# Will this change to a Trainium2 kernel pass its check?

The kernel runs 3 model parts in a row (tinyllama, hgrn, minicpm2) on the 8 cores of one Trainium2 chip. It is written with Tile and Bass and kept as a source tree under src/, which a build step joins into one file. The check builds it, runs it in the instruction-level simulator with the race detector on, and compares the outputs with a reference. The source before the change passes.

## The change

~~~diff
--- a/src/common/boxes.py
+++ b/src/common/boxes.py
@@ -30,6 +30,9 @@
         spare, busy = self.wide[0][(self.turn[0] + 1) % 2], self.wide[1][(self.turn[1] + 1) % 2]
         flat += [spare[0:HALF, 0:n], busy[0:HALF, n // 2 : n + n // 2]]
         return [x.rearrange("p (r f) -> p r f", r=CORES) for x in flat]
+    def spare(self, c):
+        n = CORES * 2 * WIDTH
+        return self.hid[:, c * n : (c + 1) * n].rearrange("p (r j t) -> p r j t", r=CORES, j=2)
     def hidden(self, first, tiles):
         lo, n = first * CORES * WIDTH, tiles * CORES * WIDTH
         return self.hid[:, lo : lo + n].rearrange("p (r i t) -> p r i t", r=CORES, i=tiles)
--- a/src/common/glu.py
+++ b/src/common/glu.py
@@ -15,31 +15,32 @@
             self.banks = [self.kit.bank("acc", [P, 2, t]) for _ in self.tiles]
             self.factors.sums()
         lo, hi = len(self.feed) * n // parts, len(self.feed) * (n + 1) // parts
-        for ps, (first, m) in zip(self.banks, self.tiles):
-            for at, (k, rows, x) in enumerate(self.feed[lo:hi], lo):
+        for ps, first in zip(self.banks, self.tiles):
+            for at, (k, x) in enumerate(self.feed[lo:hi], lo):
                 for half, w in enumerate(self.weights):
-                    nc.tensor.matmul(ps[0:m, half, :], w.at(k, first, m, rows), x, start=at == half == 0, stop=at == len(self.feed) - 1, skip_group_check=True)
+                    done = nc.tensor.matmul(ps[:, half, :], w.at(k, first, P), x, start=at == half == 0, stop=at == len(self.feed) - 1, skip_group_check=True)
         if n == 0:
             self.factors.spread()
+        return done
     def settle(self):
         for i, ps in enumerate(self.banks):
             self.leave(i, ps)
     def tile(self, i):
-        nc, (lo, m), t = self.kit.nc, self.tiles[i], self.hid.shape[-1]
+        nc, lo, t = self.kit.nc, self.tiles[i], self.hid.shape[-1]
         if i == 0:
             self.factors.sums()
         ps = self.kit.bank("acc", [P, 2, t])
         for half, w in enumerate(self.weights):
-            accumulate(nc, ps[0:m, half, :], [(w.at(k, lo, m, rows), x) for k, rows, x in self.feed])
+            accumulate(nc, ps[:, half, :], [(w.at(k, lo, P), x) for k, x in self.feed])
         if i == 0:
             self.factors.spread()
         self.leave(i, ps)
     def leave(self, i, ps):
-        nc, m, t = self.kit.nc, self.tiles[i][1], self.hid.shape[-1]
+        nc, t = self.kit.nc, self.hid.shape[-1]
         both, act = self.kit.glu_work(i)
-        nc.vector.tensor_mul(both[0:m], ps[0:m], self.factors.out[0:m].unsqueeze(1).to_broadcast([m, 2, t]))
-        nc.scalar.activation(act[0:m], both[0:m, 0, :], ACT.Silu)
-        nc.vector.tensor_mul(self.hid[0:m, i, :], act[0:m], both[0:m, 1, :])
+        nc.vector.tensor_mul(both[:], ps[:], self.factors.out[:].unsqueeze(1).to_broadcast([P, 2, t]))
+        nc.scalar.activation(act[:], both[:, 0, :], ACT.Silu)
+        nc.vector.tensor_mul(self.hid[:, i, :], act[:], both[:, 1, :])
         if self.box is not None and i % 2:
             self.kit.line.gather(self.box[:, :, i - 1 : i + 1, :], self.hid[:, i - 1 : i + 1, :])
 class Parts:
@@ -51,7 +52,7 @@
         ps = self.kit.bank("acc", [P, 2, self.hid.shape[-1]])
         for j in range(2):
             col = (2 * s + j) * P
-            self.last = accumulate(self.kit.nc, ps[:, j, :], [(self.w.at(i, col, P, m), self.hid[0:m, i, :]) for i, (_, m) in enumerate(self.tiles)])
+            self.last = accumulate(self.kit.nc, ps[:, j, :], [(self.w.at(i, col, P), self.hid[:, i, :]) for i in range(len(self.tiles))])
         self.evac.copy(self.part[:, s], ps[:])
 def close(kit, got, x1, out):
     nc = kit.nc
@@ -73,11 +74,10 @@
             self.ps = self.kit.bank("acc", [P, 2, t])
         for r in range(self.box.shape[1]):
             for i in range(first, min(first + 2, last)):
-                m = self.tiles[i][1]
                 for j in range(2):
                     begin, end = first == r == i == j == 0, r == self.box.shape[1] - 1 and i == last - 1
-                    lhsT = self.w.at(r * last + i, j * P, P, m)
-                    done = nc.tensor.matmul(self.ps[:, j, :], lhsT, self.box[0:m, r, i, :], start=begin, stop=end, skip_group_check=True)
+                    lhsT = self.w.at(r * last + i, j * P, P)
+                    done = nc.tensor.matmul(self.ps[:, j, :], lhsT, self.box[:, r, i, :], start=begin, stop=end, skip_group_check=True)
                     self.arrived.setdefault(first // 2, done)
     def leave(self):
         self.kit.nc.vector.tensor_add(self.out, self.ps[:], self.x1)
--- a/src/common/weights.py
+++ b/src/common/weights.py
@@ -12,9 +12,9 @@
         self.ranges = part_sizes(k, parts)
         self.tiles = tiles or [kit.take(f"{name}.{i}") for i in range(parts)]
         self.place = {kk: (i, kk - a) for i, (a, b) in enumerate(self.ranges) for kk in range(a, b)}
-    def at(self, k, lo, n, p=P):
+    def at(self, k, lo, n):
         i, kk = self.place[k]
-        return self.tiles[i][0:p, kk, lo : lo + n]
+        return self.tiles[i][:, kk, lo : lo + n]
     def loads(self, *sources):
         out = []
         for tile, (a, b) in zip(self.tiles, self.ranges):
--- a/src/hgrn/config.py
+++ b/src/hgrn/config.py
@@ -6,7 +6,7 @@
 CH = 192
 CT = 96
 HID = 512
-HID_TILES = tuple((i * 128, 128) for i in range(4))
+HID_TILES = (0, 128, 256, 384)
 SHIFT = 1.5
 SHARDS = {
     "hgrn_w_y": (None, ALL),
--- a/src/hgrn/ffn.py
+++ b/src/hgrn/ffn.py
@@ -14,7 +14,7 @@
     gx_all, ss_all = kit.kept["h_feed"][c]
     rstd, hid = kit.take(f"h_rstd{c}"), kit.take(f"h_hid{c}")
     factors = norms.Factors(kit, ss_all[0:OWNERS, :], kit.take(f"h_rstd_col{c}"), rstd, D)
-    feed = [(k, P, gx_all[:, k // 2, k % 2, :]) for k in range(KT)]
+    feed = [(k, gx_all[:, k // 2, k % 2, :]) for k in range(KT)]
     return glu.GateUp(kit, feed, kit.kept["h_w_gu"], HID_TILES, factors, hid, box(kit, c))
 def box(kit, c):
     return kit.boxes.hidden(c * len(HID_TILES), len(HID_TILES))
--- a/src/schedule.py
+++ b/src/schedule.py
@@ -80,22 +80,25 @@
     push(h_project.loads(kit) + h_oproj.loads(kit), after=down.last)
 def second_layer(kit):
     push = kit.stream.push
-    up = t_ffn.gate_up(kit, 1).steps()
-    steps.run(up[:3])
+    up = t_ffn.gate_up(kit, 1)
+    wave = up.wave_steps(4)
+    steps.run(wave[:1])
     mark = t_ffn.close(kit, 0)
     h_enter.send(kit, 0)
-    steps.run(up[3:4])
+    push(h_ffn.loads(kit), after=mark)
+    steps.run(wave[1:2])
     h_enter.send_sums(kit, 0)
-    push(h_ffn.loads(kit), after=mark)
-    steps.run(up[4:])
+    steps.run(wave[2:])
+    push(m_cache.key_loads(kit) + m_qkv.loads(kit) + h_ffn.down_loads(kit))
+    ahead = h_project.steps(kit, 0)
+    steps.run(ahead[:4])
     down = t_ffn.down(kit, 1)
     steps.run(down.steps())
     t_ffn.deal(kit, 1)
-    push(m_cache.key_loads(kit) + m_qkv.loads(kit) + h_ffn.down_loads(kit))
-    steps.run(h_project.steps(kit, 0))
+    steps.run(ahead[4:])
+    h_oproj.send(kit, 0)
     t_ffn.close(kit, 1)
     h_enter.send(kit, 1)
-    h_oproj.send(kit, 0)
     h_oproj.run(kit, 0)
     h_enter.send_sums(kit, 1)
     m_cache.turn_keys(kit, Evac(kit.nc), range(0, 3))
@@ -117,14 +120,12 @@
     push = kit.stream.push
     push(m_oproj.loads(kit) + m_ffn.loads(kit), after=m_qkv.run(kit))
     m_attention.scores(kit)
-    for c in range(COUNT):
-        for i in range(2):
-            done.store(c, i, toks[0][c], kit.outs[0])
+    for layer, out in enumerate(kit.outs[:2]):
+        for c in range(COUNT):
+            for i in range(2):
+                done.store(c, i, toks[layer][c], out)
     m_attention.mix(kit)
     m_oproj.run(kit)
-    for c in range(COUNT):
-        for i in range(2):
-            done.store(c, i, toks[1][c], kit.outs[1])
     m_ffn.run(kit)
     m_close.run(kit)
 
--- a/src/tinyllama/config.py
+++ b/src/tinyllama/config.py
@@ -5,7 +5,8 @@
 E = 64
 HID = 704
 OWN = 256
-HID_TILES = ((0, 128), (128, 128), (256, 128), (384, 128), (512, 128), (640, 64))
+HID_TILES = (0, 128, 256, 384, 512, HID - 128)
+REPEATED = 64
 TILES = 3
 SCALE = 0.125
 GU_PARTS = 4
--- a/src/tinyllama/ffn.py
+++ b/src/tinyllama/ffn.py
@@ -3,27 +3,29 @@
 from src.common.stream import Load
 from src.common.types import CORES, P
 from src.common.weights import Weights, rows, zipped
-from src.tinyllama.config import D, GU_PARTS, HID_TILES, KT
+from src.tinyllama.config import D, GU_PARTS, HID, HID_TILES, KT, REPEATED
 def loads(kit):
     kit.kept["t_w_gu"] = pair = [Weights(kit, f"t_w_{name}", KT, GU_PARTS) for name in ("gate", "up")]
     return zipped(*[w.loads((0, rows(kit.ins[f"tinyllama_w_{name}"]))) for w, name in zip(pair, ("gate", "up"))])
 def down_loads(kit):
     kit.kept["t_w_down"] = w = Weights(kit, "t_w_down", len(HID_TILES), len(HID_TILES))
-    src = kit.ins["tinyllama_w_down"]
-    return [Load(tile, ((tile[0:m, 0, :], src[lo : lo + m, :]),)) for tile, (lo, m) in zip(w.tiles, HID_TILES)]
+    src, last = kit.ins["tinyllama_w_down"], w.tiles[-1]
+    kit.nc.gpsimd.memset(last[0:REPEATED], 0.0)
+    loads = [Load(tile, ((tile[:, 0, :], src[lo : lo + P, :]),)) for tile, lo in zip(w.tiles, HID_TILES[:-1])]
+    return loads + [Load(last, ((last[REPEATED:P, 0, :], src[HID - P + REPEATED : HID, :]),))]
 def gate_up(kit, c):
     gx_all, ss_all = kit.kept["t_feed"][c]
     rstd, hid = kit.take(f"t_rstd{c}"), kit.take(f"t_hid{c}")
     factors = norms.Factors(kit, ss_all, kit.take(f"t_rstd_col{c}"), rstd, D)
-    feed = [(2 * r + j, P, gx_all[:, r, j, :]) for r in range(CORES) for j in range(2)]
+    feed = [(2 * r + j, gx_all[:, r, j, :]) for r in range(CORES) for j in range(2)]
     kit.kept.setdefault("t_hid", []).append(hid)
     return glu.GateUp(kit, feed, kit.kept["t_w_gu"], HID_TILES, factors, hid)
 def down(kit, c):
-    part = kit.kept["t_part"] = kit.take(f"t_part{c}")
+    part = kit.kept["t_part"] = kit.boxes.spare(c)
     return glu.Parts(kit, kit.kept["t_hid"][c], kit.kept["t_w_down"], HID_TILES, part, Evac(kit.nc))
 def deal(kit, c):
     got = kit.boxes.next(c)
-    kit.line.scatter(got, kit.kept.pop("t_part")[:])
+    kit.line.scatter(got, kit.kept.pop("t_part"))
     kit.kept.setdefault("t_got", []).append(got)
 def close(kit, c):
     y = kit.take(f"t_y{c}")
--- a/src/tinyllama/plan.py
+++ b/src/tinyllama/plan.py
@@ -1,7 +1,7 @@
 from src.common import weights
 from src.common.arena import Buf, each
 from src.common.chunks import HALF, HALVES, TOKENS, WIDTH
-from src.common.types import BF16, CORES, F32, P
+from src.common.types import BF16, F32, P
 from src.tinyllama.config import D, E, GU_PARTS, HEADS, HID, HID_TILES, KT, OWN, TILES
 PLAN = [
     *[Buf(f"t_x{j}", (P, D), BF16, "start", "start") for j in range(TILES)],
@@ -37,7 +37,6 @@
     *weights.bufs("t_w_gate", KT, HID, GU_PARTS, "start", "t_ffn1"),
     *weights.bufs("t_w_up", KT, HID, GU_PARTS, "start", "t_ffn1"),
     *weights.bufs("t_w_down", len(HID_TILES), D, len(HID_TILES), "start", "h_project"),
-    *each("t_part", (P, CORES, 2, WIDTH), BF16, "t_ffn", "h_project"),
     *each("t_hid", (P, len(HID_TILES), WIDTH), BF16, "t_ffn", "h_project"),
     *each("t_y", (P, 2, WIDTH), BF16, "t_ffn", "m_close"),
 ]
~~~

## Review

The diff makes wave_steps(4) in src/schedule.py replace steps() for the second gate-up chunk, and turns matmuls to full 128 rows in src/common/glu.py. This look asks how wave, wave_steps, settle and Parts use banks and weights before the change, and how many "acc" banks a wave holds at once.

~~~text
$ cat -n src/common/glu.py | sed -n '1,80p'
1	from src.common import norms
2	from src.common.matmul import accumulate
3	from src.common.types import ACT, P
4	class GateUp:
5	    def __init__(self, kit, feed, weights, tiles, factors, hid, box=None):
6	        self.kit, self.feed, self.weights, self.tiles, self.factors, self.hid = kit, feed, weights, tiles, factors, hid
7	        self.box = box
8	    def steps(self):
9	        return [lambda i=i: self.tile(i) for i in range(len(self.tiles))]
10	    def wave_steps(self, parts):
11	        return [*[lambda n=n: self.wave(n, parts) for n in range(parts)], self.settle]
12	    def wave(self, n, parts):
13	        nc, t = self.kit.nc, self.hid.shape[-1]
14	        if n == 0:
15	            self.banks = [self.kit.bank("acc", [P, 2, t]) for _ in self.tiles]
16	            self.factors.sums()
17	        lo, hi = len(self.feed) * n // parts, len(self.feed) * (n + 1) // parts
18	        for ps, (first, m) in zip(self.banks, self.tiles):
19	            for at, (k, rows, x) in enumerate(self.feed[lo:hi], lo):
20	                for half, w in enumerate(self.weights):
21	                    nc.tensor.matmul(ps[0:m, half, :], w.at(k, first, m, rows), x, start=at == half == 0, stop=at == len(self.feed) - 1, skip_group_check=True)
22	        if n == 0:
23	            self.factors.spread()
24	    def settle(self):
25	        for i, ps in enumerate(self.banks):
26	            self.leave(i, ps)
27	    def tile(self, i):
28	        nc, (lo, m), t = self.kit.nc, self.tiles[i], self.hid.shape[-1]
29	        if i == 0:
30	            self.factors.sums()
31	        ps = self.kit.bank("acc", [P, 2, t])
32	        for half, w in enumerate(self.weights):
33	            accumulate(nc, ps[0:m, half, :], [(w.at(k, lo, m, rows), x) for k, rows, x in self.feed])
34	        if i == 0:
35	            self.factors.spread()
36	        self.leave(i, ps)
37	    def leave(self, i, ps):
38	        nc, m, t = self.kit.nc, self.tiles[i][1], self.hid.shape[-1]
39	        both, act = self.kit.glu_work(i)
40	        nc.vector.tensor_mul(both[0:m], ps[0:m], self.factors.out[0:m].unsqueeze(1).to_broadcast([m, 2, t]))
41	        nc.scalar.activation(act[0:m], both[0:m, 0, :], ACT.Silu)
42	        nc.vector.tensor_mul(self.hid[0:m, i, :], act[0:m], both[0:m, 1, :])
43	        if self.box is not None and i % 2:
44	            self.kit.line.gather(self.box[:, :, i - 1 : i + 1, :], self.hid[:, i - 1 : i + 1, :])
45	class Parts:
46	    def __init__(self, kit, hid, w_down, tiles, part, evac):
47	        self.kit, self.hid, self.w, self.tiles, self.part, self.evac = kit, hid, w_down, tiles, part, evac
48	    def steps(self):
49	        return [lambda s=s: self.owner(s) for s in range(self.part.shape[1])]
50	    def owner(self, s):
51	        ps = self.kit.bank("acc", [P, 2, self.hid.shape[-1]])
52	        for j in range(2):
53	            col = (2 * s + j) * P
54	            self.last = accumulate(self.kit.nc, ps[:, j, :], [(self.w.at(i, col, P, m), self.hid[0:m, i, :]) for i, (_, m) in enumerate(self.tiles)])
55	        self.evac.copy(self.part[:, s], ps[:])
56	def close(kit, got, x1, out):
57	    nc = kit.nc
58	    ps = kit.bank("acc", list(x1.shape))
59	    for r in range(got.shape[1]):
60	        done = nc.tensor.matmul(ps[:].rearrange("p j t -> p (j t)"), kit.consts.ident[:], got[:, r].rearrange("p j t -> p (j t)"), start=r == 0, stop=r == got.shape[1] - 1)
61	    nc.vector.tensor_add(out, ps[:], x1)
62	    return done
63	class Down:
64	    def __init__(self, kit, box, w_down, tiles, x1, out):
65	        self.kit, self.box, self.w, self.tiles, self.x1, self.out = kit, box, w_down, tiles, x1, out
66	        self.arrived = {}
67	    def steps(self):
68	        pairs = range(0, len(self.tiles), 2)
69	        return [*[lambda i=i: self.pair(i) for i in pairs], self.leave]
70	    def pair(self, first):
71	        nc, t, last = self.kit.nc, self.out.shape[-1], len(self.tiles)
72	        if first == 0:
73	            self.ps = self.kit.bank("acc", [P, 2, t])
74	        for r in range(self.box.shape[1]):
75	            for i in range(first, min(first + 2, last)):
76	                m = self.tiles[i][1]
77	                for j in range(2):
78	                    begin, end = first == r == i == j == 0, r == self.box.shape[1] - 1 and i == last - 1
79	                    lhsT = self.w.at(r * last + i, j * P, P, m)
80	                    done = nc.tensor.matmul(self.ps[:, j, :], lhsT, self.box[0:m, r, i, :], start=begin, stop=end, skip_group_check=True)
~~~

Lines 11-26 show that wave takes one "acc" bank per tile at n == 0 and settle releases nothing until all parts ran; how many banks exist was not shown. This look asks where kit.bank, \"acc\" and Banks are set, who else takes banks, and who uses wave_steps.

~~~text
$ grep -rnE '[Bb]anks|def bank|\.bank\(|wave_steps|psum|PSUM' src
src/minicpm2/close.py:8:    ps = kit.bank("wide", [B, KT, P], dtype=BF16)
src/minicpm2/attention.py:7:    s = kit.bank("wide", [HEADS, 1024])
src/minicpm2/attention.py:14:    ps = kit.bank("tr", [P, POS_TILES + 1, HEADS], dtype=BF16)
src/minicpm2/attention.py:25:    ps = kit.bank("acc", [P, 3, HEADS])
src/minicpm2/ffn.py:27:    sums = kit.bank("acc", [B, 1])
src/minicpm2/ffn.py:31:    pair = [kit.bank("acc", [P, HID_TILES, B]) for _ in range(2)]
src/minicpm2/ffn.py:45:    ps = kit.bank("acc", [P, KT, B])
src/minicpm2/cache.py:20:        ps = kit.bank("tr", [P, POS_TILES, P], dtype=BF16)
src/minicpm2/qkv.py:32:    ps = kit.bank("acc", [B, 1])
src/minicpm2/qkv.py:39:    raw, turned = kit.take("m_raw"), kit.bank("acc", [P, G + 1, B])
src/minicpm2/qkv.py:40:    ps = kit.bank("acc", [P, G + 1, B])
src/minicpm2/qkv.py:60:    ps = kit.bank("acc", [B, E])
src/minicpm2/qkv.py:63:    rep = kit.bank("acc", [v_rep.shape[0], P])
src/minicpm2/oproj.py:12:    one = kit.bank("acc", [E, B * G])
src/minicpm2/oproj.py:15:    ps = kit.bank("acc", [P, KT, B])
src/minicpm2/oproj.py:24:    ps = kit.bank("acc", [P, KT, B])
src/schedule.py:3:from src.common.banks import Banks
src/schedule.py:34:    with tc.sbuf_pool(name="arena", bufs=1) as sbuf, tc.psum_pool(name="banks", bufs=1) as psum:
src/schedule.py:37:        kit = Kit(tc, tc.nc, ins, outs, arena, Banks(psum), Stream(tc), mail, Line(tc, mail.all()))
src/schedule.py:76:    steps.run(t_ffn.gate_up(kit, 0).wave_steps(4))
src/common/kit.py:13:    banks: object
src/common/kit.py:28:    def bank(self, ring, shape, **kw):
src/common/kit.py:29:        return self.banks.take(ring, shape, **kw)
src/common/outputs.py:11:        ps = self.kit.bank("tr", [HALF, HALVES, 2, P], dtype=BF16)
src/common/banks.py:4:class Banks:
src/common/consts.py:49:        ps = self.kit.bank("tr", [P, P], dtype=BF16)
src/common/rope.py:11:    ps = kit.bank("tr", [P, tiles, P], dtype=BF16)
src/common/rope.py:19:        turned = kit.bank("acc", [P, out.shape[-1]])
src/common/glu.py:10:    def wave_steps(self, parts):
src/common/glu.py:15:            self.banks = [self.kit.bank("acc", [P, 2, t]) for _ in self.tiles]
src/common/glu.py:18:        for ps, (first, m) in zip(self.banks, self.tiles):
src/common/glu.py:25:        for i, ps in enumerate(self.banks):
src/common/glu.py:31:        ps = self.kit.bank("acc", [P, 2, t])
src/common/glu.py:51:        ps = self.kit.bank("acc", [P, 2, self.hid.shape[-1]])
src/common/glu.py:58:    ps = kit.bank("acc", list(x1.shape))
src/common/glu.py:73:            self.ps = self.kit.bank("acc", [P, 2, t])
src/common/norms.py:17:    ps = kit.bank("tr", [1, row.shape[-1]])
src/common/norms.py:26:        ps = kit.bank("tr", [n, parts])
src/common/norms.py:36:    ps = kit.bank("tr", [P, parts * n])
src/tinyllama/attention.py:16:        s = kit.bank("acc", [P, n])
(52 lines in all)
~~~

The grep shows src/common/banks.py:4 as the class behind kit.bank, takers of the \"acc\" ring in several files, and a first wave at src/schedule.py:76. This look asks how many banks the \"acc\" ring has and how a bank is freed or reused when a seventh taker such as close arrives.

~~~text
$ cat -n src/common/banks.py | sed -n '1,40p'
1	from concourse import mybir
2	BANK_BYTES = 2048
3	RINGS = {"acc": (0, 1, 2, 3, 4, 5), "wide": (0, 2, 4), "tr": (6, 7)}
4	class Banks:
5	    def __init__(self, pool):
6	        self.pool, self.turn, self.count = pool, dict.fromkeys(RINGS, 0), 0
7	    def take(self, ring, shape, dtype=mybir.dt.float32):
8	        bank = RINGS[ring][self.turn[ring] % len(RINGS[ring])]
9	        self.turn[ring] += 1
10	        self.count += 1
11	        return self.pool.tile(list(shape), dtype, name=f"{ring}{self.count}", offset=bank * BANK_BYTES)
~~~

The first grep printed src/schedule.py:76 as the place where chunk 0 already runs its wave, and the diff edits the lines after it. This look asks which steps take \"acc\" banks between the first wave part and settle, and in what order the two layers call them.

~~~text
$ cat -n src/schedule.py | sed -n '28,107p'
28	from src.tinyllama import oproj as t_oproj
29	from src.tinyllama import plan as t_plan
30	from src.tinyllama import qkv as t_qkv
31	from src.tinyllama import vectors as t_vectors
32	def run(tc, ins, outs):
33	    plan = [*consts.PLAN, *workspace.PLAN, *boxes.PLAN, *outputs.PLAN, *t_plan.PLAN, *h_plan.PLAN, *m_plan.PLAN]
34	    with tc.sbuf_pool(name="arena", bufs=1) as sbuf, tc.psum_pool(name="banks", bufs=1) as psum:
35	        arena = Arena(sbuf, plan)
36	        mail = boxes.Boxes(arena)
37	        kit = Kit(tc, tc.nc, ins, outs, arena, Banks(psum), Stream(tc), mail, Line(tc, mail.all()))
38	        with tc.manual_schedule(engines={PE, POOL}):
39	            first_loads(kit)
40	            first_layer(kit)
41	            second_layer(kit)
42	            third_layer(kit)
43	def first_loads(kit):
44	    push = kit.stream.push
45	    push(t_embed.loads(kit))
46	    kit.start()
47	    t_embed.small_loads(kit)
48	    push(t_qkv.loads(kit))
49	    kit.find_core()
50	    push(t_oproj.loads(kit))
51	def first_layer(kit):
52	    push = kit.stream.push
53	    t_embed.run(kit)
54	    t_qkv.double_key(kit)
55	    t_qkv.run(kit)
56	    late = t_ffn.loads(kit)
57	    push(late[:6])
58	    t_vectors.add(kit)
59	    h_vectors.add(kit)
60	    m_setup.vectors(kit)
61	    t_attention.start(kit)
62	    t_attention.scores(kit, 0)
63	    t_attention.scores(kit, 1)
64	    t_attention.mix(kit, 0)
65	    t_attention.scores(kit, 2)
66	    t_attention.mix(kit, 1)
67	    t_oproj.send(kit, 0)
68	    t_attention.mix(kit, 2)
69	    t_oproj.send(kit, 1)
70	    kit.vectors.finish()
71	    h_project.biases(kit)
72	    m_setup.matrices(kit)
73	    for c in range(COUNT):
74	        mark = t_oproj.run(kit, c)
75	    push(late[6:] + t_ffn.down_loads(kit), after=mark)
76	    steps.run(t_ffn.gate_up(kit, 0).wave_steps(4))
77	    down = t_ffn.down(kit, 0)
78	    steps.run(down.steps())
79	    t_ffn.deal(kit, 0)
80	    push(h_project.loads(kit) + h_oproj.loads(kit), after=down.last)
81	def second_layer(kit):
82	    push = kit.stream.push
83	    up = t_ffn.gate_up(kit, 1).steps()
84	    steps.run(up[:3])
85	    mark = t_ffn.close(kit, 0)
86	    h_enter.send(kit, 0)
87	    steps.run(up[3:4])
88	    h_enter.send_sums(kit, 0)
89	    push(h_ffn.loads(kit), after=mark)
90	    steps.run(up[4:])
91	    down = t_ffn.down(kit, 1)
92	    steps.run(down.steps())
93	    t_ffn.deal(kit, 1)
94	    push(m_cache.key_loads(kit) + m_qkv.loads(kit) + h_ffn.down_loads(kit))
95	    steps.run(h_project.steps(kit, 0))
96	    t_ffn.close(kit, 1)
97	    h_enter.send(kit, 1)
98	    h_oproj.send(kit, 0)
99	    h_oproj.run(kit, 0)
100	    h_enter.send_sums(kit, 1)
101	    m_cache.turn_keys(kit, Evac(kit.nc), range(0, 3))
102	    steps.run(h_project.steps(kit, 1))
103	    h_oproj.send(kit, 1)
104	    push(m_cache.value_loads(kit), after=kit.kept["h_arrived"])
105	    steps.run(h_ffn.gate_up(kit, 0).steps())
106	    h_oproj.run(kit, 1)
107	    m_setup.blanks(kit)
~~~

src/common/banks.py:3-11 shows six \"acc\" banks placed at fixed offsets in rotation, and the diff of src/schedule.py puts t_ffn.close(kit, 0) inside the new wave, before settle. Since wave holds one bank per tile and HID_TILES has six, this look asks where the library's pool places a tile with offset= over a live one.

~~~text
$ grep -rnE 'offset: |offset=|def release|overlap|deadlock|Deadlock|released' lib/concourse/tile.py
(library or docs, not printed)
~~~

lib/concourse/tile.py lines 78, 93, 596, 751, 770, 772, 780, 2147, 2149 and 2724 matched, and none shows the placement by offset. This look asks which library file defines what a tile allocated over a live tile's bytes does.

~~~text
$ grep -rnE 'offset: int|offset=[a-z]|tile at (an|the same) offset|share bytes|overlapping tile|TileRelease|tile_release|after (its|it was) release|stale' lib/concourse
(library or docs, not printed)
~~~

The placement rule for a tile with offset= still lacks a line. This look asks whether the docs pages state when a tile over live bytes waits for, or invalidates, the older tile.

~~~text
$ grep -rnE 'offset=|overlap|[Dd]eadlock' docs
(library or docs, not printed)
~~~

The docs grep pointed to docs/trainium-docs/programming-models/02-tile.md lines 46-66 on tile offsets; the start says that overlapping tiles are allowed and that a tile's first write waits for tiles written earlier on the same bytes. This look asks what ends that wait.

~~~text
$ cat -n docs/trainium-docs/programming-models/02-tile.md | sed -n '27,72p'
(library or docs, not printed)
~~~

02-tile.md line 48 says that a first write waits for the last use of tiles written earlier on its bytes. The call t_ffn.close printed at src/schedule.py:85 is the next point: does it take an \"acc\" bank on the tensor engine, and for which data?

~~~text
$ cat -n src/tinyllama/ffn.py | sed -n '1,40p'
1	from src.common import glu, norms
2	from src.common.evac import Evac
3	from src.common.stream import Load
4	from src.common.types import CORES, P
5	from src.common.weights import Weights, rows, zipped
6	from src.tinyllama.config import D, GU_PARTS, HID_TILES, KT
7	def loads(kit):
8	    kit.kept["t_w_gu"] = pair = [Weights(kit, f"t_w_{name}", KT, GU_PARTS) for name in ("gate", "up")]
9	    return zipped(*[w.loads((0, rows(kit.ins[f"tinyllama_w_{name}"]))) for w, name in zip(pair, ("gate", "up"))])
10	def down_loads(kit):
11	    kit.kept["t_w_down"] = w = Weights(kit, "t_w_down", len(HID_TILES), len(HID_TILES))
12	    src = kit.ins["tinyllama_w_down"]
13	    return [Load(tile, ((tile[0:m, 0, :], src[lo : lo + m, :]),)) for tile, (lo, m) in zip(w.tiles, HID_TILES)]
14	def gate_up(kit, c):
15	    gx_all, ss_all = kit.kept["t_feed"][c]
16	    rstd, hid = kit.take(f"t_rstd{c}"), kit.take(f"t_hid{c}")
17	    factors = norms.Factors(kit, ss_all, kit.take(f"t_rstd_col{c}"), rstd, D)
18	    feed = [(2 * r + j, P, gx_all[:, r, j, :]) for r in range(CORES) for j in range(2)]
19	    kit.kept.setdefault("t_hid", []).append(hid)
20	    return glu.GateUp(kit, feed, kit.kept["t_w_gu"], HID_TILES, factors, hid)
21	def down(kit, c):
22	    part = kit.kept["t_part"] = kit.take(f"t_part{c}")
23	    return glu.Parts(kit, kit.kept["t_hid"][c], kit.kept["t_w_down"], HID_TILES, part, Evac(kit.nc))
24	def deal(kit, c):
25	    got = kit.boxes.next(c)
26	    kit.line.scatter(got, kit.kept.pop("t_part")[:])
27	    kit.kept.setdefault("t_got", []).append(got)
28	def close(kit, c):
29	    y = kit.take(f"t_y{c}")
30	    kit.kept.setdefault("t_y", []).append(y)
31	    return glu.close(kit, kit.kept["t_got"][c], kit.kept["t_x1"][c][:], y[:])
~~~

src/schedule.py:38 puts PE and POOL under manual_schedule, and its lines 84-87 run tile steps through steps.run around close, where the diff puts wave parts. This look asks whether steps.run calls the steps at once in list order, and which file sets Buf or tile bytes for the boxes that spare() uses.

~~~text
$ grep -rnE 'def run\(steps|def run\(|step\(\)|self\.hid\b.*=|Buf\("(wide|hid|box)|def manual_schedule|t_got|boxes\.(next|hidden)' src/common
src/common/steps.py:1:def run(steps):
src/common/steps.py:3:        step()
src/common/boxes.py:8:    Buf("hid_box", (P, CORES * HID_TILES * WIDTH), BF16, "start", "end"),
src/common/boxes.py:14:        self.hid = arena.take("hid_box")
src/common/boxes.py:35:        return self.hid[:, lo : lo + n].rearrange("p (r i t) -> p r i t", r=CORES, i=tiles)
src/common/glu.py:6:        self.kit, self.feed, self.weights, self.tiles, self.factors, self.hid = kit, feed, weights, tiles, factors, hid
src/common/glu.py:47:        self.kit, self.hid, self.w, self.tiles, self.part, self.evac = kit, hid, w_down, tiles, part, evac
~~~

src/common/steps.py:1-3 calls each step at once in order; src/common/boxes.py:8-14 keeps one hid_box from start to end, and src/tinyllama/ffn.py:28-31 passes the call to glu.close, which takes an \"acc\" bank. This look asks whether manual_schedule pins the tensor engine to program order.

~~~text
$ grep -rnE manual_schedule docs/trainium-docs/programming-models/02-tile.md
(library or docs, not printed)
~~~

src/common/boxes.py:8 and 35 show hid_box with HID_TILES widths but not its count. This look asks how many widths hid_box holds and which slices hidden and next use, since spare(c) of the diff takes bytes there.

~~~text
$ cat -n src/common/boxes.py | sed -n '1,36p'
1	from src.common.arena import Buf
2	from src.common.chunks import COUNT, HALF, WIDTH
3	from src.common.types import BF16, CORES, F32, P
4	HID_TILES = 8
5	PLAN = [
6	    *[Buf(f"box{c}{i}", (P, CORES * 2 * WIDTH), BF16, "start", "end") for c in range(COUNT) for i in range(2)],
7	    *[Buf(f"row_box{c}{i}", (CORES, WIDTH), F32, "start", "end") for c in range(COUNT) for i in range(2)],
8	    Buf("hid_box", (P, CORES * HID_TILES * WIDTH), BF16, "start", "end"),
9	]
10	class Boxes:
11	    def __init__(self, arena):
12	        self.wide = [[arena.take(f"box{c}{i}") for i in range(2)] for c in range(COUNT)]
13	        self.rows = [[arena.take(f"row_box{c}{i}") for i in range(2)] for c in range(COUNT)]
14	        self.hid = arena.take("hid_box")
15	        self.turn, self.row_turn = [0] * COUNT, [0] * COUNT
16	    def all(self):
17	        pairs = [box for kind in (self.wide, self.rows) for pair in kind for box in pair]
18	        return [box[:] for box in (*pairs, self.hid)]
19	    def next(self, c, width=WIDTH, parts=2):
20	        box = self.wide[c][self.turn[c] % 2]
21	        self.turn[c] += 1
22	        return box[:, 0 : CORES * parts * width].rearrange("p (r j t) -> p r j t", r=CORES, j=parts)
23	    def next_row(self, c):
24	        box = self.rows[c][self.row_turn[c] % 2]
25	        self.row_turn[c] += 1
26	        return box[:]
27	    def outputs(self):
28	        n = CORES * 2 * P
29	        flat = [self.hid[0:HALF, i * n : (i + 1) * n] for i in range(CORES * HID_TILES * WIDTH // n)]
30	        spare, busy = self.wide[0][(self.turn[0] + 1) % 2], self.wide[1][(self.turn[1] + 1) % 2]
31	        flat += [spare[0:HALF, 0:n], busy[0:HALF, n // 2 : n + n // 2]]
32	        return [x.rearrange("p (r f) -> p r f", r=CORES) for x in flat]
33	    def hidden(self, first, tiles):
34	        lo, n = first * CORES * WIDTH, tiles * CORES * WIDTH
35	        return self.hid[:, lo : lo + n].rearrange("p (r i t) -> p r i t", r=CORES, i=tiles)
~~~

02-tile.md:184 answers the order question: inside a manual_schedule region, listed engines keep written order and Tile still adds the waits that the data needs. boxes.py:4-8 gives hid_box eight tile widths. Working the banks: wave takes six of six, close takes a seventh. The ordering of remote writes into hid_box against spare(c) was not read. The check is to show whether the banks decide the outcome.

## Verdict

1. The change replaces steps() for chunk 1 in second_layer by wave_steps(4), with t_ffn.close(kit, 0) between wave[:1] and wave[1:2].
2. Before, tile (glu.py:27-36) took one "acc" bank, finished its sums and called leave at once, so close after up[:3] found earlier banks finished with.
3. Now wave 0 takes a bank for each of six HID_TILES (glu.py:15). "acc" has exactly six banks in rotation (banks.py:3-11). The norms takers that the grep printed use "tr". Close (ffn.py:28-31, glu.py:58) takes the seventh, 7 - 6 = 1, so the offset of the wave's first bank, for any starting turn.
4. Close's first matmul must wait for the last use of that older tile (02-tile.md:48). That use is in settle (glu.py:24-26, 40), which needs wave parts 1 to 3. Those are matmuls written after close (glu.py:21). PE keeps written order (schedule.py:38, 02-tile.md:184). Close waits for settle, and settle waits for matmuls behind close: a cycle.
5. Chunk 0 has no such taker between its parts (schedule.py:76).
6. spare(c) ends at 2 x 2 = 4 of eight hid_box widths (boxes.py:4-8), so it fits. Its order against remote gathers, the memset of the last down tile and the moved stores remain open, weighed below the bank cycle, which likely stops the build first.

Forecast: deadlock.

## The check

~~~text
tile_stack_tinyllama_hgrn_minicpm2.py: 46 modules, 1465 lines
E   concourse.bass_interp.DeadlockException: Deadlock detected!
E   Tile h_w_down.0_1454 (needed by I-3242, InstRemoteWaitInc from src/common/stream.py:17) is waiting for a slot of tag 'offset=123392 bytes=16384 bufs=1 align_bytes=32' of pool 'arena' (bufs=1); live tiles on the bytes of that tag's free slots: t_w_gate.1_435, t_w_gate.2_436.
E   Tile m_w_gate.0_2563 (needed by I-3257, InstRemoteWaitInc from src/common/stream.py:17) is waiting for a slot of tag 'offset=68608 bytes=11520 bufs=1 align_bytes=32' of pool 'arena' (bufs=1); live tiles on the bytes of that tag's free slots: h_w_o_1163, h_w_up.0_1259.
E   Tile m_w_o_2562 (needed by I-3252, InstRemoteWaitInc from src/common/stream.py:17) is waiting for a slot of tag 'offset=111936 bytes=9216 bufs=1 align_bytes=32' of pool 'arena' (bufs=1); live tiles on the bytes of that tag's free slots: h_w_yuf.0_1162.
E   Tile m_w_once_1453 (needed by I-3237, InstRemoteWaitInc from src/common/stream.py:17) is waiting for a slot of tag 'offset=100416 bytes=7680 bufs=1 align_bytes=32' of pool 'arena' (bufs=1); live tiles on the bytes of that tag's free slots: t_w_down.3_772, t_w_down.4_773, t_w_down.5_774.
E   Tile acc77_1241 (needed by I-1242, InstMatmult from src/common/glu.py:61) is waiting for a slot of tag 'offset=0 bytes=2048 bufs=1 align_bytes=32' of pool 'banks' (bufs=1); all of that tag's slots are held by acc69_1177.
E   Tile m_k_sb.0_1449 (needed by I-3217, InstRemoteWaitInc from src/common/stream.py:17) is waiting for a slot of tag 'offset=168960 bytes=3840 bufs=1 align_bytes=32' of pool 'arena' (bufs=1); live tiles on the bytes of that tag's free slots: t_rstd1_1174.
E   If the tiles on a line above must be live at the same time, raise bufs= for their tag or give some of them another tag.
E   If tiles on the same bytes must be live at the same time, give one of them other bytes, for example with offset= or a larger ring window.
Core 0 deadlocked waiting for tile slot h_w_down.0_1454 (space=SB, bytes=2097152, tag=Some("offset=123392 bytes=16384 bufs=1 align_bytes=32_arena_95")) in I-3242
Core 0 deadlocked waiting for tile slot m_w_gate.0_2563 (space=SB, bytes=1474560, tag=Some("offset=68608 bytes=11520 bufs=1 align_bytes=32_arena_95")) in I-3257
Core 0 deadlocked waiting for tile slot m_w_o_2562 (space=SB, bytes=1179648, tag=Some("offset=111936 bytes=9216 bufs=1 align_bytes=32_arena_95")) in I-3252
Core 0 deadlocked waiting for tile slot m_w_once_1453 (space=SB, bytes=983040, tag=Some("offset=100416 bytes=7680 bufs=1 align_bytes=32_arena_95")) in I-3237
Core 0 deadlocked waiting for tile slot acc77_1241 (space=PSUM, bytes=262144, tag=Some("offset=0 bytes=2048 bufs=1 align_bytes=32_banks_98")) in I-1242
Core 0 deadlocked waiting for tile slot m_k_sb.0_1449 (space=SB, bytes=491520, tag=Some("offset=168960 bytes=3840 bufs=1 align_bytes=32_arena_95")) in I-3217
(cores stuck: [0]; every core's waits and its program are in check.log)
1 failed
~~~

## Finding the cause

The message answers the bank question: acc77 of src/common/glu.py:61 waits for the slot held by acc69 at offset 0, and the other waiting tiles are needed at src/common/stream.py:17. This look asks which \"acc\" or \"tr\" banks the hgrn code takes, since steps between wave parts must take none that the wave holds.

~~~text
$ grep -rnE 'bank\(|glu\.|norms\.' src/hgrn
src/hgrn/project.py:17:    factors = norms.Factors(kit, ss_all[0:OWNERS, :], kit.take(f"h_rstd0_col{c}"), rstd, D)
src/hgrn/project.py:29:    ps = banks[m, i] = kit.bank("acc", [CT, factors.out.shape[-1]])
src/hgrn/enter.py:16:    norms.square_sums(kit, [sq[:, j, :] for j in range(2)], ss[:])
src/hgrn/ffn.py:16:    factors = norms.Factors(kit, ss_all[0:OWNERS, :], kit.take(f"h_rstd_col{c}"), rstd, D)
src/hgrn/ffn.py:18:    return glu.GateUp(kit, feed, kit.kept["h_w_gu"], HID_TILES, factors, hid, box(kit, c))
src/hgrn/ffn.py:24:    return glu.Down(kit, box(kit, c), kit.kept["h_w_down"], HID_TILES, kit.kept["h_x1"][c][:], y[:])
src/hgrn/oproj.py:20:    ps = kit.bank("acc", [P, 2, t])
src/hgrn/oproj.py:30:    norms.square_sums(kit, [sq[:, j, :] for j in range(2)], ss[:])
~~~

The first grep printed norms.py:17, 26 and 36 as takers of the \"tr\" ring, whose two banks could give close a place outside the wave. This look asks whether those takers finish with their banks within one call or keep one across steps.

~~~text
$ cat -n src/common/norms.py | sed -n '1,60p'
1	from src.common.types import ACT, ALU, P
2	EPS = 1e-6
3	def token_factors(kit, x, junks, out, width):
4	    nc = kit.nc
5	    for j, tile in enumerate(x):
6	        if j % 2 == 0:
7	            nc.scalar.activation(junks[0], tile[:], ACT.Square, accum_out=out[:, j : j + 1])
8	        else:
9	            nc.vector.scalar_tensor_tensor(junks[1], tile[:], 1.0, tile[:], ALU.mult, ALU.mult, accum_out=out[:, j : j + 1])
10	    finish(kit, out, out, 1.0 / width)
11	def finish(kit, out, sums, scale):
12	    nc = kit.nc
13	    nc.vector.tensor_scalar(out, sums, scale, EPS, ALU.mult, ALU.add)
14	    nc.gpsimd.tensor_tensor(out, out, kit.consts.minus_half[0 : out.shape[0]].to_broadcast(list(out.shape)), ALU.pow)
15	def square_sums(kit, squares, row):
16	    nc = kit.nc
17	    ps = kit.bank("tr", [1, row.shape[-1]])
18	    for i, sq in enumerate(squares):
19	        nc.tensor.matmul(ps[:], kit.consts.ones_col[0 : sq.shape[0], :], sq, start=i == 0, stop=i == len(squares) - 1)
20	    nc.vector.tensor_copy(row, ps[:])
21	class Factors:
22	    def __init__(self, kit, sums, col, out, width):
23	        self.kit, self.part_sums, self.col, self.out, self.width = kit, sums, col, out, width
24	    def sums(self):
25	        kit, (n, parts) = self.kit, self.col.shape
26	        ps = kit.bank("tr", [n, parts])
27	        for i in range(parts):
28	            lhsT = self.part_sums[:, i * n : (i + 1) * n]
29	            kit.nc.tensor.matmul(ps[:, i : i + 1], lhsT, kit.consts.ones_rows[0 : lhsT.shape[0], 0:1], start=True, stop=True)
30	        finish(kit, self.col, ps[:], 1.0 / self.width)
31	    def spread(self):
32	        spread(self.kit, self.col, self.out)
33	def spread(kit, col, out):
34	    nc = kit.nc
35	    n, parts = col.shape
36	    ps = kit.bank("tr", [P, parts * n])
37	    for i in range(parts):
38	        nc.tensor.matmul(ps[:, i * n : (i + 1) * n], col[:, i : i + 1].to_broadcast([n, P]), kit.consts.ident_f32[0:n, 0:n], start=True, stop=True)
39	    nc.scalar.copy(out, ps[:])
~~~

The norms takers fill and empty their \"tr\" bank inside one call (norms.py:15-39). In src/hgrn, project.py:29 stores an \"acc\" bank in a table, and the change splits h_project.steps around t_ffn.down. This look asks whether a bank survives from ahead[:4] to ahead[4:], past the \"acc\" takers of Parts.

~~~text
$ cat -n src/hgrn/project.py | sed -n '1,75p'
1	from src.common import norms
2	from src.common.matmul import accumulate
3	from src.common.types import ACT, ALU
4	from src.common.weights import Weights, rows
5	from src.hgrn.config import CH, CT, D, KT, OWNERS, SHIFT
6	def loads(kit):
7	    kit.kept["h_w_yuf"] = w = Weights(kit, "h_w_yuf", KT, 1)
8	    return w.loads(*[(i * CH, rows(kit.ins[f"hgrn_w_{name}"])) for i, name in enumerate("yuf")])
9	def biases(kit):
10	    half = kit.take("h_half_bias")
11	    c = kit.vectors.at["h_b_f"]
12	    kit.nc.vector.tensor_scalar(half[:], kit.vectors.cols[0:CT, c : c + 2], SHIFT, 0.5, ALU.add, ALU.mult)
13	    kit.kept["h_half_bias"] = half
14	def steps(kit, c):
15	    gy_all, ss_all = kit.kept["h_in"][c]
16	    rstd, mixT = kit.take(f"h_rstd0{c}"), kit.take(f"h_mixT{c}")
17	    factors = norms.Factors(kit, ss_all[0:OWNERS, :], kit.take(f"h_rstd0_col{c}"), rstd, D)
18	    kit.kept.setdefault("h_mixT", []).append(mixT)
19	    banks = {}
20	    out = []
21	    for m in range(2):
22	        out += [lambda m=m, i=i: group(kit, m, i, gy_all, factors, banks) for i in (2, 1, 0)]
23	        out.append(lambda m=m: scan(kit, c, m, [banks.pop((m, i)) for i in range(3)], rstd, mixT))
24	    return out
25	def group(kit, m, i, gy_all, factors, banks):
26	    w = kit.kept["h_w_yuf"]
27	    if m == 0 and i == 2:
28	        factors.sums()
29	    ps = banks[m, i] = kit.bank("acc", [CT, factors.out.shape[-1]])
30	    kit.kept["h_arrived"] = accumulate(kit.nc, ps[:], [(w.at(k, i * CH + m * CT, CT), gy_all[:, k // 2, k % 2, :]) for k in range(KT)])
31	    if m == 0 and i == 2:
32	        factors.spread()
33	def scan(kit, c, m, ps, rstd, mixT):
34	    nc = kit.nc
35	    pre, side, keep, lose, feed = (kit.arena.again(f"h_{name}{m}") for name in ("pre", "side", "keep", "lose", "feed"))
36	    trail = kit.take(f"h_trail{m}_{c}")
37	    for i in range(3):
38	        nc.vector.tensor_mul(pre[:, i, :], ps[i][:], rstd[0:CT])
39	    nc.scalar.activation(side[:, 0], pre[:, 0, :], ACT.Silu)
40	    nc.scalar.activation(keep[:, 0], pre[:, 2, :], ACT.Tanh, bias=kit.kept["h_half_bias"][:, m : m + 1], scale=0.5)
41	    nc.vector.tensor_scalar(lose[:, 0], keep[:, 0], -0.5, 0.5, ALU.mult, ALU.add)
42	    nc.vector.tensor_scalar(keep[:, 0], keep[:, 0], 0.5, 0.5, ALU.mult, ALU.add)
43	    nc.vector.scalar_tensor_tensor(feed[:, 0], pre[:, 1, :], kit.vectors.col("h_b_u", m, CT), lose[:, 0], ALU.add, ALU.mult)
44	    before = kit.kept.get(f"h_state{m}")
45	    start = 0.0 if before is None else before[:, 0, -1:]
46	    nc.vector.tensor_tensor_scan(trail[:, 0], keep[:, 0], feed[:, 0], start, ALU.mult, ALU.add)
47	    kit.kept[f"h_state{m}"] = trail
48	    nc.vector.tensor_mul(mixT[:, m, :], trail[:, 0], side[:, 0])
~~~

The arena lines of the message place tiles by byte offsets, and some of the plan entries in the diff end at \"t_ffn1\" and \"h_project\", so the ranges of the moved loads matter too. This look asks which buffers the plans keep over these stages.

~~~text
$ grep -rnE 't_ffn|h_project|h_enter|t_ffn1|"m_qkv"|WIDTH =|COUNT =' src
src/minicpm2/plan.py:8:    *weights.bufs("m_k_sb", B, POS_TILES * E, CACHE_PARTS, "h_project", "h_ffn"),
src/minicpm2/plan.py:12:    Buf("m_w_qkv", (P, KT, QKV), BF16, "h_ffn", "m_qkv"),
src/minicpm2/plan.py:17:    Buf("m_rot", (P, P), BF16, "start", "m_qkv"),
src/minicpm2/plan.py:21:    Buf("m_sq", (P, KT, B), BF16, "m_qkv", "m_ffn"),
src/minicpm2/plan.py:22:    Buf("m_xg", (P, KT, B), F32, "m_qkv", "m_qkv"),
src/minicpm2/plan.py:23:    Buf("m_h", (P, KT, B), BF16, "m_qkv", "m_qkv"),
src/minicpm2/plan.py:24:    Buf("m_rstd_col", (B, 1), F32, "m_qkv", "m_qkv"),
src/minicpm2/plan.py:25:    Buf("m_rstd", (P, B), F32, "m_qkv", "m_qkv"),
src/minicpm2/plan.py:26:    Buf("m_raw", (P, G + 1, B), BF16, "m_qkv", "m_qkv"),
src/minicpm2/plan.py:27:    Buf("m_v_new", (B, 2, E), BF16, "m_qkv", "m_attend"),
src/minicpm2/plan.py:28:    Buf("m_v_rep", (HEADS, P), BF16, "m_qkv", "m_attend"),
src/schedule.py:11:from src.hgrn import enter as h_enter
src/schedule.py:15:from src.hgrn import project as h_project
src/schedule.py:27:from src.tinyllama import ffn as t_ffn
src/schedule.py:56:    late = t_ffn.loads(kit)
src/schedule.py:71:    h_project.biases(kit)
src/schedule.py:75:    push(late[6:] + t_ffn.down_loads(kit), after=mark)
src/schedule.py:76:    steps.run(t_ffn.gate_up(kit, 0).wave_steps(4))
src/schedule.py:77:    down = t_ffn.down(kit, 0)
src/schedule.py:79:    t_ffn.deal(kit, 0)
src/schedule.py:80:    push(h_project.loads(kit) + h_oproj.loads(kit), after=down.last)
src/schedule.py:83:    up = t_ffn.gate_up(kit, 1)
src/schedule.py:86:    mark = t_ffn.close(kit, 0)
src/schedule.py:87:    h_enter.send(kit, 0)
src/schedule.py:90:    h_enter.send_sums(kit, 0)
src/schedule.py:93:    ahead = h_project.steps(kit, 0)
src/schedule.py:95:    down = t_ffn.down(kit, 1)
src/schedule.py:97:    t_ffn.deal(kit, 1)
src/schedule.py:100:    t_ffn.close(kit, 1)
src/schedule.py:101:    h_enter.send(kit, 1)
src/schedule.py:103:    h_enter.send_sums(kit, 1)
src/schedule.py:105:    steps.run(h_project.steps(kit, 1))
src/common/epochs.py:6:    "t_ffn",
src/common/epochs.py:7:    "t_ffn1",
src/common/epochs.py:8:    "h_project",
src/common/epochs.py:12:    "m_qkv",
src/common/chunks.py:2:COUNT = 2
src/common/chunks.py:3:WIDTH = TOKENS // COUNT
src/tinyllama/plan.py:31:    *each("t_x1", (P, 2, WIDTH), F32, "t_mix", "h_project"),
src/tinyllama/plan.py:33:    *each("t_gx", (P, 2, WIDTH), BF16, "t_mix", "t_ffn"),
(57 lines in all)
~~~

project.py:20-24 orders three groups and then a scan per m, so ahead[:4] empties its three \"acc\" banks before Parts. The moved push remains: the message has m_w_once, needed at src/common/stream.py:17, waiting with t_w_down tiles live on its bytes. This look asks which engine push issues from.

~~~text
$ cat -n src/common/stream.py | sed -n '1,45p'
1	from dataclasses import dataclass
2	from concourse import mybir
3	RING = 24
4	SYNC = mybir.DependencyInfo(mybir.DependencyClass.Sync, mybir.DependencyReason.DATA)
5	@dataclass(frozen=True)
6	class Load:
7	    tile: object
8	    moves: tuple
9	class Stream:
10	    def __init__(self, tc):
11	        self.tc, self.nc, self.turn = tc, tc.nc, 0
12	        self.ring = [tc.alloc_semaphore(f"stream{i}") for i in range(RING)]
13	    def push(self, loads, after=None):
14	        for load in loads:
15	            sem = self.ring[self.turn % RING]
16	            self.turn += 1
17	            with self.tc.tile_critical(name=f"load{self.turn}", done={(sem, 16 * len(load.moves)): [load.tile[:]]}) as section:
18	                for out, src in load.moves:
19	                    self.nc.sync.dma_start(out=out, in_=src).then_inc(sem, 16)
20	            if after is not None:
21	                self.tc.add_manual_dep(section, after.ins.name, SYNC, reason="leave the DMA engines to the exchange")
22	    def small(self, out, src):
23	        self.nc.sync.dma_start(out=out, in_=src)
24	def whole(tile, src):
25	    return Load(tile, ((tile[:], src),))
~~~

The same message names acc69 as the holder, and the numbers 69 to 77 count takers of all rings in order. This look asks which instructions of h_enter run between close and the next wave part, and on which engines, so that no second wait of this kind is left.

~~~text
$ grep -rnE 'nc\.(tensor|vector|scalar|gpsimd|sync)\.|cc\.|def |bank\(|\.gather|\.scatter' src/hgrn/enter.py
4:def send(kit, c):
9:        nc.vector.tensor_scalar_mul(gy[:, j, :], y[:, j, :], kit.vectors.col("h_g_a", j))
10:    nc.scalar.activation(sq[:], y[:], ACT.Square)
12:    kit.line.gather(gy_all, gy[:])
14:def send_sums(kit, c):
18:    kit.line.gather(ss_all, ss[:], ROWS)
~~~

stream.py:13-19 puts the dma_start on nc.sync, not on PE or POOL, and enter.py:4-18 shows no bank except square_sums of norms, in \"tr\". This look asks whether glu.close has a second caller, and which \"tr\" takers exist beyond the lines of the first grep, before close is moved to that ring.

~~~text
$ grep -rnE 'glu\.close|import close|bank\("tr"|(t_ffn|h_enter)\.(close|send)' src
src/minicpm2/attention.py:14:    ps = kit.bank("tr", [P, POS_TILES + 1, HEADS], dtype=BF16)
src/minicpm2/cache.py:20:        ps = kit.bank("tr", [P, POS_TILES, P], dtype=BF16)
src/schedule.py:19:from src.minicpm2 import close as m_close
src/schedule.py:86:    mark = t_ffn.close(kit, 0)
src/schedule.py:87:    h_enter.send(kit, 0)
src/schedule.py:90:    h_enter.send_sums(kit, 0)
src/schedule.py:100:    t_ffn.close(kit, 1)
src/schedule.py:101:    h_enter.send(kit, 1)
src/schedule.py:103:    h_enter.send_sums(kit, 1)
src/common/outputs.py:11:        ps = self.kit.bank("tr", [HALF, HALVES, 2, P], dtype=BF16)
src/common/consts.py:49:        ps = self.kit.bank("tr", [P, P], dtype=BF16)
src/common/rope.py:11:    ps = kit.bank("tr", [P, tiles, P], dtype=BF16)
src/common/norms.py:17:    ps = kit.bank("tr", [1, row.shape[-1]])
src/common/norms.py:26:        ps = kit.bank("tr", [n, parts])
src/common/norms.py:36:    ps = kit.bank("tr", [P, parts * n])
src/tinyllama/attention.py:26:        ps = kit.bank("tr", [P, j + 1, P], dtype=BF16)
src/tinyllama/ffn.py:33:    return glu.close(kit, kit.kept["t_got"][c], kit.kept["t_x1"][c][:], y[:])
~~~

The size of a bank tile for close is the other condition: banks.py:2 gives 2048 bytes per bank, and t_x1 has shape (P, 2, WIDTH) at src/tinyllama/plan.py:31. This look asks for the value of TOKENS, from which WIDTH follows at chunks.py:3.

~~~text
$ grep -rnE 'TOKENS =|WIDTH =|COUNT =|HALF' src/common/chunks.py
1:TOKENS = 384
2:COUNT = 2
3:WIDTH = TOKENS // COUNT
4:HALF = 96
5:HALVES = WIDTH // HALF
~~~

The grep answers that src/tinyllama/ffn.py:33 holds the caller of glu.close and lists the \"tr\" takers, and chunks.py:1-3 gives WIDTH = 384 / 2 = 192. The bank of close then needs 2 x 192 x 4 = 1536 of 2048 bytes. This run asks whether close in \"tr\" removes the cycle and whether anything else fails.

The scheduler stops at acc77 of src/common/glu.py:61, the bank tile of close, which needs the slot at offset 0 held by acc69. In src/schedule.py the change runs wave[:1] of chunk 1, then t_ffn.close(kit, 0), then wave[1:2]. Wave part 0 takes six "acc" banks at glu.py:15, and src/common/banks.py:3 gives that ring six, so the next take, in close, lands on the first. That bank is in use until settle reads it, after wave parts 1 to 3, whose matmuls stand behind close on PE under manual_schedule (schedule.py:38). Close and settle wait on each other. The loads in the message wait for t_w_gate, t_rstd1, t_w_down, h_w_o, h_w_up and h_w_yuf tiles, likely as a consequence. The wave and the place of close in it set it off.

~~~diff
--- a/src/common/glu.py
+++ b/src/common/glu.py
@@ -56,7 +56,7 @@
         self.evac.copy(self.part[:, s], ps[:])
 def close(kit, got, x1, out):
     nc = kit.nc
-    ps = kit.bank("acc", list(x1.shape))
+    ps = kit.bank("tr", list(x1.shape))
     for r in range(got.shape[1]):
         done = nc.tensor.matmul(ps[:].rearrange("p j t -> p (j t)"), kit.consts.ident[:], got[:, r].rearrange("p j t -> p (j t)"), start=r == 0, stop=r == got.shape[1] - 1)
     nc.vector.tensor_add(out, ps[:], x1)
~~~

The kernel likely builds and passes: close gets one of the two "tr" banks, whose norms takers finish within their call, and the wave keeps its six banks. A leftover risk is the order of spare(c) in hid_box against remote gathers.

~~~text
tile_stack_tinyllama_hgrn_minicpm2.py: 46 modules, 1465 lines
Relative error of output 0 in the simulator: 4.787e-03
Relative error of output 1 in the simulator: 6.384e-03
Relative error of output 2 in the simulator: 6.167e-03
1 passed
~~~

## Why

In src/schedule.py the change calls t_ffn.close(kit, 0) after wave part 0 of chunk 1. That part takes all six "acc" banks (src/common/glu.py:15, banks.py:3), so close's tile acc77 falls on acc69, the wave's first. By 02-tile.md:48, the first write to a tile placed with offset= waits for the last use of earlier-written tiles that share its bytes. For acc69 that use is in settle, after parts 1 to 3, whose matmuls stand behind close on PE, which keeps written order in the manual_schedule region (schedule.py:38, 02-tile.md:184). The build stopped with acc77 waiting for acc69; the run with only close's bank moved to "tr" passed.

In these runs, close taking an "acc" bank inside a six-bank wave failed, while close between tiles that each finished with their bank, and close in "tr" inside the wave, held.

Read before the verdict: src/common/glu.py:1-80, src/common/banks.py:1-40, src/schedule.py:28-107, docs/trainium-docs/programming-models/02-tile.md:27-72, src/tinyllama/ffn.py:1-40, src/common/boxes.py:1-36.
